# Will this change to a Trainium2 kernel pass its check?

The kernel runs 3 model parts in a row (dcn, ernie, nllbd) on the 8 cores of one Trainium2 chip. It is written with Tile and Bass and kept as a source tree under src/, which a build step joins into one file. The check builds it, runs it in the instruction-level simulator with the race detector on, and compares the outputs with a reference. The source before the change passes.

## The change

~~~diff
--- a/src/common/exchange.py
+++ b/src/common/exchange.py
@@ -21,16 +21,16 @@
         self.sem = dict(zip(landings, cc.sems, strict=True))
         self.arrival: dict[str, float] = {}
         self.rings_free = 0.0
-        self.quiet, self.next_send = 0.0, 0.0
+        self.next_send = 0.0
         self.deferred: list = []
-    def fence(self, behind) -> None:
-        kit = self.kit
-        fence = kit.nc.gpsimd.memset(kit.sb("fence")[:], 0.0)
-        sync = mybir.DependencyInfo(mybir.DependencyClass.Sync, mybir.DependencyReason.DATA)
-        kit.tc.add_manual_dep(fence.ins, behind.ins.name, sync, reason="sends behind a landed exchange")
+    def _touch(self, name: str):
+        some = self.landings[name]
+        while len(some.shape) > 2:
+            some = some[:, 0]
+        return self.kit.nc.gpsimd.tensor_copy(out=self.kit.sb("fence")[:1, :1], in_=some[:1, :1])
     def send_deferred(self) -> None:
         kit, now = self.kit, self.kit.clock.now
-        while self.deferred and (kit.long_done or self.quiet <= now < self.next_send - AHEAD):
+        while self.deferred and (kit.long_done or now < self.next_send - AHEAD):
             name, src, form = self.deferred.pop(0)
             self._send(name, src, form)
     def _send(self, name: str, src, form: dict) -> None:
@@ -46,10 +46,14 @@
             self.send_deferred()
             return
         self._send(name, src, form)
-        if name in self.kit.expected:
-            self.arrival[name] = self.kit.clock.now + self.kit.expected[name]
-        self.quiet = self.arrival[name]
-        self.next_send = self.quiet + self.kit.windows.get(name, 0.0)
+        if name in self.kit.exchanges:
+            took, until = self.kit.exchanges[name]
+            self.arrival[name] = self.kit.clock.now + took
+            self.next_send = self.arrival[name] + until
+            self.kit.event(name, self._touch(name))
+            for send in self.kit.hooks.get(name, []):
+                send()
+            self.send_deferred()
     def gather(self, name: str, src, pattern: str, sizes=None, fill: bool = False) -> None:
         self._broadcast(name, src, fill, repeat=pattern, sizes=sizes)
     def scatter(self, name: str, src, pattern: str, sizes=None, fill: bool = False) -> None:
--- a/src/common/kit.py
+++ b/src/common/kit.py
@@ -16,10 +16,8 @@
         self.arena = Arena(sbuf, psum, slots, stages, SBUF_LIMIT)
         self.stream, self.pipeline = Stream(self, loads), Pipeline(self)
         self.sb, self.ring = self.arena.sb, self.arena.ring
-        self.windows: dict[str, float] = {}
-        self.expected: dict[str, float] = {}
+        self.exchanges: dict[str, tuple] = {}
         self.hooks: dict[str, list] = {}
-        self.landed: list = []
         self.log: list[tuple[str, float]] = []
         self.rank = self.tc.nc.sync.partition_id()
         self.parity = self.rank % 2
@@ -39,13 +37,4 @@
         return self.arena.slots[slot].born in self.entered
     def event(self, name: str, inst=None) -> None:
         self.stream.event(name, inst)
-        if name in self.hooks:
-            self.landed.append((name, inst))
-    def call_hooks(self) -> None:
-        while self.landed:
-            name, inst = self.landed.pop(0)
-            self.net.fence(inst)
-            for send in self.hooks[name]:
-                send()
-        self.net.send_deferred()
 
--- a/src/common/mm.py
+++ b/src/common/mm.py
@@ -9,14 +9,12 @@
     for i, (lhsT, rhs) in enumerate(pairs):
         done.append(nc.tensor.matmul(out, lhsT=lhsT, rhs=rhs, start=first and i == 0, stop=last and i == len(pairs) - 1))
     return done[0]
-def in_units(nc, out, pairs, columns: int, unit: float = 0.9, started=None):
+def in_units(nc, out, pairs, columns: int, unit: float = 0.9):
     pairs = list(pairs)
     step = max(1, round(unit / busy(1, columns)))
     for a in range(0, len(pairs), step):
         part = pairs[a : a + step]
-        first = accumulate(nc, out, part, a == 0, a + step >= len(pairs))
-        if started and a == 0:
-            started(first)
+        accumulate(nc, out, part, a == 0, a + step >= len(pairs))
         yield busy(len(part), columns), 0.0
 def turn(kit, ps, src, rows: int) -> None:
     kit.nc.tensor.transpose(out=ps, in_=src, identity=kit.sb("ident")[:rows, :rows])
@@ -33,9 +31,6 @@
     tokens = ps.shape[0]
     pairs = [(ones[:1, :tokens], row) for row in rows] + [(lhsT(k), weight(k)) for k in range(k_tiles)]
     return accumulate(nc, ps, pairs)
-def scale_rows(kit, weight, k_tiles, gain: str, multiply) -> None:
-    for k in k_tiles:
-        multiply(weight[:, k, :], weight[:, k, :], kit.vec.col(gain, k))
 def warm(kit, microseconds: float) -> None:
     some, n = kit.sb("warm"), 256
     count = int(microseconds / busy(1, n))
--- a/src/common/vectors.py
+++ b/src/common/vectors.py
@@ -47,6 +47,10 @@
         group = self.home[name]
         i = group.at[name] + k
         return self.kit.sb(group.name)[:, i : i + 1]
+    def cols(self, name: str, count: int, tokens: int):
+        group = self.home[name]
+        a = group.at[name]
+        return self.kit.sb(group.name)[:, a : a + count].unsqueeze(2).broadcast_to([P, count, tokens])
     def row(self, name: str, start: int, width: int):
         group = self.home[name]
         a = group.at[name] + start
--- a/src/ernie/enter.py
+++ b/src/ernie/enter.py
@@ -14,14 +14,22 @@
     nc.vector.tensor_tensor(out=ss[:, 0:1], in0=ss[:, 0:1], in1=ss[:, 1:2], op=ALU.add)
     nc.vector.tensor_scalar(out=ss[:, 0:1], in0=ss[:, 0:1], scalar1=1.0 / D, scalar2=EPS, op0=ALU.mult, op1=ALU.add)
     root(kit, ss[:, 0:1], P)
-    yield busy(8, P), 1.0
-    rstd = yield from spread(kit, ring, ss[:, 0:1], kit.sb("ernie.diag")[:], kit.sb("perm32")[:])
-    for part in range(PARTS):
-        cols = slice(part * SHARE, (part + 1) * SHARE)
-        over = rstd[:, cols].unsqueeze(1).broadcast_to([P, KD, SHARE])
-        nc.vector.tensor_tensor(out=kit.sb(f"ernie.hT.{'abc'[part]}")[:], in0=yT[:, :, cols], in1=over, op=ALU.mult)
-        if part == 0:
-            gather(kit, part)
+    gained = kit.sb("ernie.y0g")
+    for cols in (slice(0, SHARE), slice(SHARE, MINE)):
+        over = kit.vec.cols("ernie_g_a", KD, cols.stop - cols.start)
+        nc.vector.tensor_tensor(out=gained[:, :, cols], in0=yT[:, :, cols], in1=over, op=ALU.mult)
+        if cols.start == 0:
+            yield busy(8, P), 1.0
+            rstd = yield from spread(kit, ring, ss[:, 0:1], kit.sb("ernie.diag")[:], kit.sb("perm32")[:])
+            times_rstd(kit, rstd, 0)
+            gather(kit, 0)
+    for part in range(1, PARTS):
+        times_rstd(kit, rstd, part)
+    gather(kit, 1)
+def times_rstd(kit, rstd, part: int) -> None:
+    cols = slice(part * SHARE, (part + 1) * SHARE)
+    over = rstd[:, cols].unsqueeze(1).broadcast_to([P, KD, SHARE])
+    kit.nc.vector.tensor_tensor(out=kit.sb(f"ernie.hT.{'abc'[part]}")[:], in0=kit.sb("ernie.y0g")[:, :, cols], in1=over, op=ALU.mult)
 def gather(kit, part: int) -> None:
     name = "abc"[part]
     kit.net.gather(f"ernie.hT.all.{name}", kit.sb(f"ernie.hT.{name}")[:], "R p k t -> S p R k t", fill=part > 0)
--- a/src/ernie/leave.py
+++ b/src/ernie/leave.py
@@ -4,9 +4,8 @@
     at = lambda name: kit.sb(f"ernie.{name}.{c.name}")
     nc, part, yT, y = kit.nc, at("part.in"), at("yT"), at("y")
     ps = ring.next((P, KD, c.share), F32)
-    landed = lambda inst: kit.event(f"ernie.part.{c.name}", inst)
     pairs = [(kit.sb("ident")[:], part[:, r, :, :]) for r in range(CORES)]
-    yield from in_units(nc, ps[:], pairs, KD * c.share, started=landed)
+    yield from in_units(nc, ps[:], pairs, KD * c.share)
     nc.vector.tensor_tensor(out=yT[:], in0=ps[:], in1=at("x1T")[:], op=ALU.add)
     yield 0.0, 0.8
     back = ring.next((c.share, KD, P), BF16)
--- a/src/ernie/mlp.py
+++ b/src/ernie/mlp.py
@@ -17,9 +17,8 @@
     for m in range(KH):
         ps = ring.next((P, 2, n if 2 * n <= HALF else HALF), F32)[:, :, :n]
         for i, w in enumerate((wg, wu)):
-            landed = (lambda inst: kit.event(f"ernie.h2T.{c.name}", inst)) if m == i == 0 else None
             pairs = [(w[:, k, m * P : (m + 1) * P], every[:, :, k, :]) for k in range(KD)]
-            for unit in in_units(nc, ps[:, i, :], pairs, n, started=landed):
+            for unit in in_units(nc, ps[:, i, :], pairs, n):
                 yield unit
                 settle()
         pending.append((m, ps))
--- a/src/ernie/oproj.py
+++ b/src/ernie/oproj.py
@@ -2,24 +2,23 @@
 from src.common.mm import in_units
 from src.common.norms import end_mean_square, mean_square, spread
 from src.ernie.config import ALL_HEADS, EPS, HEADS
-def run(kit, ring, c, beside=lambda: None):
+def run(kit, ring, c):
     at = lambda name: kit.sb(f"ernie.{name}.{c.name}")
     nc, mix, x1T, h2T = kit.nc, at("mix.in"), at("x1T"), at("h2T")
     wo = [kit.sb(f"ernie.wo.{i}") for i in range(4)]
     ps = ring.next((P, KD, c.share), F32)
     for n in range(KD):
         pairs = [(wo[i // 4][:, i % 4, n * P : (n + 1) * P], mix[:, i // HEADS, i % HEADS, :]) for i in range(ALL_HEADS)]
-        landed = (lambda inst: kit.event(f"ernie.mix.{c.name}", inst)) if n == 0 else None
-        yield from in_units(nc, ps[:, n, :], pairs, max(c.share, 54), started=landed)
+        yield from in_units(nc, ps[:, n, :], pairs, c.share)
     nc.vector.tensor_tensor(out=x1T[:], in0=ps[:], in1=kit.sb("ernie.y0T")[:, :, c.mine], op=ALU.add)
-    beside()
-    yield 0.0, 1.2
+    yield 0.0, 0.9
     ps = ring.next((c.share, 1), F32)
     mean_square(kit, ps[:], x1T[:], at("sq")[:])
     end_mean_square(kit, at("ms")[:], ps[:], EPS)
-    beside()
-    yield 0.3, 1.2
+    gained = at("x1g")
+    nc.vector.tensor_tensor(out=gained[:], in0=x1T[:], in1=kit.vec.cols("ernie_g_m", KD, c.share), op=ALU.mult)
+    yield 0.2, 1.2
     rstd = yield from spread(kit, ring, at("ms")[:], at("diag")[:], kit.sb("ident32")[: c.share, : c.share])
-    nc.vector.tensor_tensor(out=h2T[:], in0=x1T[:], in1=rstd[:].unsqueeze(1).broadcast_to([P, KD, c.share]), op=ALU.mult)
+    nc.vector.tensor_tensor(out=h2T[:], in0=gained[:], in1=rstd[:].unsqueeze(1).broadcast_to([P, KD, c.share]), op=ALU.mult)
     kit.net.gather(f"ernie.h2T.all.{c.name}", h2T[:], "R p k t -> S p R k t", fill=c.fills)
 
--- a/src/ernie/plan.py
+++ b/src/ernie/plan.py
@@ -4,7 +4,7 @@
 from src.common.vectors import Group
 from src.ernie import rope
 from src.ernie.config import A, ALL_HEADS, BLOCKS, C, CHUNKS, HEADS, HIDDEN, MINE, PARTS, QUERIES, TOKENS
-GROUPS = [Group("ernie.cols", {"ernie_g_a": D, "ernie_g_m": D}, "dcn.in", "ernie.norm", "ernie.o.a")]
+GROUPS = [Group("ernie.cols", {"ernie_g_a": D, "ernie_g_m": D}, "dcn.in", "dcn.c2", "ernie.o.c")]
 KH = HIDDEN // P
 WIDE = SHARE * CORES
 def query_slots(q) -> list[Slot]:
@@ -28,6 +28,7 @@
     return [
         Slot(at("mix"), (P, CORES, HEADS, c.share), BF16, first_mix, at("o")),
         Slot(at("x1T"), (P, KD, c.share), F32, at("o"), at("out")),
+        Slot(at("x1g"), (P, KD, c.share), F32, at("o"), at("o")),
         Slot(at("sq"), (P, KD, c.share), BF16, at("o"), at("o")),
         Slot(at("ms"), (c.share, 1), F32, at("o"), at("o")),
         Slot(at("diag"), (c.share, c.share), F32, at("o"), at("o")),
@@ -67,6 +68,7 @@
         Slot("ernie.cosT", (P, TOKENS), BF16, "ernie.norm", qkv),
         Slot("ernie.sinT", (P, TOKENS), BF16, "ernie.norm", qkv),
         Slot("ernie.y0T", (P, KD, MINE), BF16, "ernie.norm", f"ernie.o.{C.name}"),
+        Slot("ernie.y0g", (P, KD, MINE), F32, "ernie.norm", "ernie.norm"),
         Slot("ernie.junk", (P, HALF), BF16, "dcn.c2", "dcn.c2", copies=2),
         Slot("ernie.ss", (P, 2), F32, "dcn.c2", "ernie.norm"),
         Slot("ernie.diag", (P, MINE), F32, "ernie.norm", "ernie.norm"),
--- a/src/ernie/qkv.py
+++ b/src/ernie/qkv.py
@@ -9,17 +9,17 @@
     def of_keys(k: int):
         tokens = every[:, :, k, :]
         return tokens.rearrange("p r (e u) -> p e r u", e=2) if q.part == 0 else tokens
-    def project(weight, rhs, n: int, started=None):
+    def project(weight, rhs, n: int):
         ps = ring.next((P, n), F32)
-        yield from in_units(nc, ps[:], [(weight[:, k, :], rhs(k)) for k in range(KD)], n, started=started)
+        yield from in_units(nc, ps[:], [(weight[:, k, :], rhs(k)) for k in range(KD)], n)
         return ps
     finish = None
-    heads = [(m, wq[:, :, m * P : (m + 1) * P], lambda k: every[:, :, k, q.start : q.start + q.share], q.cols, qT[:, m, q.cols], SCALE) for m in range(HEADS)]
-    keys = [(0, kit.sb("ernie.wk")[:], of_keys, all_cols, kT[:, all_cols], 1.0)]
-    landed = (lambda inst: kit.event(f"ernie.hT.{q.name}", inst)) if q.keys else None
-    for i, (_, weight, rhs, cols, out, scale) in enumerate(keys * q.keys + heads):
+    of_queries = lambda k: every[:, :, k, q.start : q.start + q.share]
+    heads = [(wq[:, :, m * P : (m + 1) * P], of_queries, q.cols, qT[:, m, q.cols], SCALE) for m in range(HEADS)]
+    keys = [(kit.sb("ernie.wk")[:], of_keys, all_cols, kT[:, all_cols], 1.0)]
+    for i, (weight, rhs, cols, out, scale) in enumerate(keys * q.keys + heads):
         n = cols.stop - cols.start
-        ps = yield from project(weight, rhs, n, landed if i == 0 else None)
+        ps = yield from project(weight, rhs, n)
         raw = kit.sb(f"ernie.raw.{q.name}", i)[:, :n]
         nc.scalar.activation(out=raw, in_=ps[:], func=ACT.Copy, scale=scale)
         if finish:
--- a/src/nllbd/enter.py
+++ b/src/nllbd/enter.py
@@ -1,8 +1,9 @@
 from src.common.norms import bn
 from src.nllbd.config import TOKENS
-def run(kit):
+def send(kit):
     kit.net.gather("nllbd.in", kit.sb("ernie.y.a")[:], "R q f -> S (R q) f")
-    first, *_ = [bn(kit, kit.sb("nllbd.in"), TOKENS, "nllbd", part, 2) for part in range(2)]
-    kit.event("nllbd.in", first)
     yield 0.0, 0.0
+def begin(kit) -> None:
+    for part in range(2):
+        bn(kit, kit.sb("nllbd.in"), TOKENS, "nllbd", part, 2)
 
--- a/src/nllbd/residual.py
+++ b/src/nllbd/residual.py
@@ -10,10 +10,8 @@
     for part in range(PARTS):
         a = part * n
         ps = banks[part % 2][:, part // 2 * n : (part // 2 + 1) * n]
-        first = token_major(kit, ps, lambda k: mix[:, k, :], KD, lambda k: weight[:, k, a : a + n], [kit.vec.row(f"nllbd_b_{name}", a, n)])
+        token_major(kit, ps, lambda k: mix[:, k, :], KD, lambda k: weight[:, k, a : a + n], [kit.vec.row(f"nllbd_b_{name}", a, n)])
         nc.vector.tensor_tensor(out=out[:, a : a + n], in0=ps, in1=x[:TOKENS, a : a + n], op=ALU.add)
         bn(kit, out, TOKENS, "nllbd", part, PARTS)
-        if a == 0:
-            kit.event("nllbd.mix.own" if name == "o" else "nllbd.mix.cross", first)
         yield busy(KD + 1, n), 0.0
 
--- a/src/plan.py
+++ b/src/plan.py
@@ -32,12 +32,12 @@
     return [
         *d["c0"], *d["cols"],
         *held("dcn.x", d["d1"][:1]), *d["d1"][1:], *d["d2"][:1], *d["c1"], *d["d2"][1:], *d["d3"], *d["rows"][:1], *d["c2"], *d["rows"][1:],
-        *e["cols"], *e["rope"], *n["vectors"][:1], *n["vectors"][2:], *e["heads"], *n["memory"], *e["out"][:2],
-        *held("ernie.hT.a", e["out"][2:]),
-        *held("ernie.mix.a", n["vectors"][1:2], e["up"], e["down"]),
-        *held("ernie.h2T.a", n["narrow"]),
-        *held("ernie.part.a", n["own"]),
-        *held("nllbd.in", n["cross"], n["mlp"][:1]),
+        *e["cols"], *e["rope"], *n["vectors"][:1], *n["vectors"][2:], *e["heads"], *n["memory"], *e["out"][:1],
+        *held("ernie.hT.all.a", e["out"][1:]),
+        *held("ernie.mix.in.a", n["vectors"][1:2], e["up"], e["down"]),
+        *held("ernie.h2T.all.a", n["narrow"]),
+        *held("ernie.part.in.a", n["own"][:0]),
+        *held("nllbd.in", n["own"], n["cross"], n["mlp"][:1]),
         *held("nllbd.mix.own", n["mlp"][1:]),
     ]
 
--- a/src/schedule.py
+++ b/src/schedule.py
@@ -2,7 +2,7 @@
 from src.common import consts, exchange, outputs
 from src.common.dims import D, SHARE
 from src.common.kit import Kit
-from src.common.mm import scale_rows, warm
+from src.common.mm import warm
 from src.common.vectors import Vectors
 from src.common.weave import Fill, weave
 from src.dcn import cross, deep, pairs, tail
@@ -16,7 +16,7 @@
 from src.nllbd import leave as nllbd_leave
 from src.nllbd import mlp as nllbd_mlp
 OUTPUTS = {"out0": (4, SHARE), "out1.a": (1, SHARE // 2), "out1.e": (1, SHARE // 2), "out1.b": (1, SHARE), "out1.c": (1, SHARE)}
-EXPECTED = {
+EXCHANGES = {
     "ernie.hT.all.a": (9.0, 10.0), "ernie.mix.in.a": (4.5, 7.5), "ernie.h2T.all.a": (5.0, 7.0), "ernie.part.in.a": (5.0, 3.5),
     "nllbd.in": (4.0, 14.0), "nllbd.mix.own": (4.0, 18.0), "nllbd.mix.cross": (4.0, 14.0), "nllbd.hid.all": (9.0, 3.0),
 }
@@ -29,8 +29,8 @@
         with exchange.opened(kit, landings) as kit.net:
             dcn(kit)
             kit.fill = Fill(kit.clock, filling_chain(kit), kit.net.send_deferred)
-            kit.expected, kit.windows = ({name: times[i] for name, times in EXPECTED.items()} for i in range(2))
-            weave(kit.clock, long_chain(kit), kit.fill, lambda us: warm(kit, us), kit.call_hooks, kit.end_long)
+            kit.exchanges = EXCHANGES
+            weave(kit.clock, long_chain(kit), kit.fill, lambda us: warm(kit, us), kit.net.send_deferred, kit.end_long)
             kit.enter("end.fill")
             kit.outputs["out1.c"].send()
             kit.outputs["out1.c"].own()
@@ -76,15 +76,15 @@
     tail.norm(kit)
     rope.double(kit)
     warm(kit, 3.0)
+    kit.vec.turn("ernie.cols", kit.ring(6, 1))
     tail.finish(kit, sums)
 def long_chain(kit):
     high, landed = kit.ring(6, 2), kit.net.landed
     kit.outputs = make_outputs(kit)
     y0, y1a = kit.outputs["out0"], kit.outputs["out1.a"]
     kit.hooks = {
-        "ernie.hT.a": [lambda: ernie_enter.gather(kit, 1)],
-        "ernie.mix.a": [lambda: ernie_enter.gather(kit, 2)],
-        "ernie.h2T.a": [lambda: y0.send(1)],
+        "ernie.mix.in.a": [lambda: ernie_enter.gather(kit, 2)],
+        "ernie.h2T.all.a": [lambda: y0.send(1)],
         "nllbd.in": [lambda: y0.send(1)],
         "nllbd.mix.own": [lambda: y0.send(2), lambda: y1a.send(1)],
     }
@@ -92,9 +92,6 @@
         kit.enter(name)
         yield from chain
     yield from stage("ernie.norm", ernie_enter.run(kit, kit.ring(0, 4)))
-    kit.vec.turn("ernie.cols", kit.ring(6, 1))
-    for name in ("wk", "wq", "wv"):
-        scale_rows(kit, kit.sb(f"ernie.{name}"), range(8), "ernie_g_a", kit.nc.scalar.mul)
     rope.tables(kit, kit.ring(2, 2))
     kit.vec.turn("nllbd.turned", kit.ring(7, 1))
     yield 2.0, 0.0
@@ -104,13 +101,7 @@
     yield from stage("ernie.attn.a", attention.attend(kit, "a", (0,), kit.ring(4, 2), kit.ring(6, 1), kit.ring(7, 1)))
     attention.send(kit, A)
     yield from landed("ernie.mix.in.a", 5.5)
-    to_scale = [(kit.sb(f"ernie.{name}"), k) for name in ("wg", "wu") for k in range(8)]
-    def scale_some(count: int = 4) -> None:
-        for _ in range(min(count, len(to_scale))):
-            weight, k = to_scale.pop(0)
-            scale_rows(kit, weight, [k], "ernie_g_m", kit.nc.vector.tensor_scalar_mul)
-    yield from stage("ernie.o.a", oproj.run(kit, high, A, beside=scale_some))
-    scale_some(16)
+    yield from stage("ernie.o.a", oproj.run(kit, high, A))
     yield from landed("ernie.h2T.all.a", 6.0)
     kit.vec.turn("nllbd.norms", high)
     yield from stage("ernie.up.a", mlp.up(kit, high, A))
@@ -118,8 +109,9 @@
     y0.own()
     yield from landed("ernie.part.in.a", 8.0)
     yield from stage("ernie.out.a", ernie_leave.run(kit, high, A))
-    yield from stage("nllbd.in", nllbd_enter.run(kit))
+    yield from stage("nllbd.in", nllbd_enter.send(kit))
     yield from landed("nllbd.in", 6.0)
+    nllbd_enter.begin(kit)
     yield 0.0, 1.5
     yield from narrow.norm(kit, high, kit.sb("nllbd.in"), "a", parts=2)
     yield from stage("nllbd.qkv", narrow.qkv(kit, high))
~~~

## Review

The change replaces the fence and the landed list with a touch copy issued at once after each send that is not deferred and whose name is in EXCHANGES, and moves the gains from weights to activations. Which stages and rings does src/schedule.py name up to line 80, and in what order do they run?

~~~text
$ cat -n src/schedule.py | sed -n '1,80p'
1	from src import plan
2	from src.common import consts, exchange, outputs
3	from src.common.dims import D, SHARE
4	from src.common.kit import Kit
5	from src.common.mm import scale_rows, warm
6	from src.common.vectors import Vectors
7	from src.common.weave import Fill, weave
8	from src.dcn import cross, deep, pairs, tail
9	from src.dcn import enter as dcn_enter
10	from src.ernie import attention, mlp, oproj, qkv, rope
11	from src.ernie import enter as ernie_enter
12	from src.ernie import leave as ernie_leave
13	from src.ernie.config import A, B, C, QUERIES
14	from src.nllbd import attend, memory, narrow, residual
15	from src.nllbd import enter as nllbd_enter
16	from src.nllbd import leave as nllbd_leave
17	from src.nllbd import mlp as nllbd_mlp
18	OUTPUTS = {"out0": (4, SHARE), "out1.a": (1, SHARE // 2), "out1.e": (1, SHARE // 2), "out1.b": (1, SHARE), "out1.c": (1, SHARE)}
19	EXPECTED = {
20	    "ernie.hT.all.a": (9.0, 10.0), "ernie.mix.in.a": (4.5, 7.5), "ernie.h2T.all.a": (5.0, 7.0), "ernie.part.in.a": (5.0, 3.5),
21	    "nllbd.in": (4.0, 14.0), "nllbd.mix.own": (4.0, 18.0), "nllbd.mix.cross": (4.0, 14.0), "nllbd.hid.all": (9.0, 3.0),
22	}
23	def run(tc, ins, outs) -> None:
24	    with tc.sbuf_pool(name="sbuf", bufs=1) as sbuf, tc.psum_pool(name="psum", bufs=1) as psum, tc.manual_schedule():
25	        kit = Kit(tc, ins, outs, sbuf, psum, plan.STAGES, plan.slots(), plan.loads())
26	        kit.vec = Vectors(kit, plan.GROUPS)
27	        landings = {name: kit.sb(name)[:] for name in plan.LANDINGS}
28	        landings |= {name: outputs.landing(kit, name, *sizes) for name, sizes in OUTPUTS.items()}
29	        with exchange.opened(kit, landings) as kit.net:
30	            dcn(kit)
31	            kit.fill = Fill(kit.clock, filling_chain(kit), kit.net.send_deferred)
32	            kit.expected, kit.windows = ({name: times[i] for name, times in EXPECTED.items()} for i in range(2))
33	            weave(kit.clock, long_chain(kit), kit.fill, lambda us: warm(kit, us), kit.call_hooks, kit.end_long)
34	            kit.enter("end.fill")
35	            kit.outputs["out1.c"].send()
36	            kit.outputs["out1.c"].own()
37	            nllbd_leave.finish(kit)
38	            kit.outputs["out1.c"].finish(fence=True)
39	        kit.enter("end")
40	        print("LOG", kit.clock.now, [(n, round(t, 1)) for n, t in kit.log])
41	def make_outputs(kit) -> dict:
42	    y0, ya, yb, yc = (kit.sb(name) for name in ("dcn.y", "ernie.y.a", "ernie.y.b", "ernie.y.c"))
43	    half, out = SHARE // 2, lambda name, *args, **more: outputs.Output(kit, name, *args, **more)
44	    every = [
45	        out("out0", y0[:], 0, 0, blocks=4, pieces=4),
46	        out("out1.a", ya[:], 1, 0, part=(1, 2)),
47	        out("out1.e", yb[:half, :], 1, 0, part=(0, 2)),
48	        out("out1.b", yb[half:, :], 1, 1),
49	        out("out1.c", yc[:], 1, 2),
50	    ]
51	    return {o.name: o for o in every}
52	def dcn(kit) -> None:
53	    consts.make(kit)
54	    dcn_enter.load(kit)
55	    kit.enter("dcn.in")
56	    warm(kit, 5.0)
57	    turns = kit.ring(2, 4)
58	    dcn_enter.turned(kit, turns, 0)
59	    kit.enter("dcn.c0")
60	    tiles = cross.start(kit, kit.ring(0, 2))
61	    dcn_enter.turned(kit, turns, 1)
62	    dcn_enter.own_channels(kit)
63	    kit.vec.turn("dcn.cols", kit.ring(6, 1))
64	    cross.run(kit, 0, tiles)
65	    kit.enter("dcn.d1")
66	    deep.first(kit, kit.ring(2, 4))
67	    kit.enter("dcn.d2")
68	    sums = deep.start_second(kit, kit.ring(2, 2))
69	    kit.enter("dcn.c1")
70	    cross.run(kit, 1, pairs.banks(kit.ring(0, 2), 4))
71	    deep.second(kit, sums)
72	    kit.enter("dcn.d3")
73	    sums = deep.last(kit, kit.ring(4, 4))
74	    kit.enter("dcn.c2")
75	    tail.cross(kit, kit.ring(0, 4))
76	    tail.norm(kit)
77	    rope.double(kit)
78	    warm(kit, 3.0)
79	    tail.finish(kit, sums)
80	def long_chain(kit):
~~~

Those lines showed stages and rings: dcn holds sums from ring(4, 4) until tail.finish, and the change puts a turn on ring(6, 1) between. How do src/common/arena.py's slots and rings place bytes and banks?

~~~text
$ cat -n src/common/arena.py | sed -n '1,80p'
1	from dataclasses import dataclass
2	from src.common.dims import BANK, BANKS, P, size_of
3	ALIGN = 32
4	MARGINS = ((16.0, 20.0), (12.0, 15.0), (8.0, 15.0), (5.0, 12.0), (1.0, 10.0))
5	@dataclass(frozen=True)
6	class Stage:
7	    name: str
8	    start: float
9	    end: float
10	    fills: bool = False
11	@dataclass(frozen=True)
12	class Slot:
13	    name: str
14	    shape: tuple
15	    dtype: object
16	    born: str
17	    dies: str
18	    copies: int = 1
19	    @property
20	    def stride(self) -> int:
21	        n = size_of(self.dtype)
22	        for d in self.shape[1:]:
23	            n *= d
24	        return -(-n // ALIGN) * ALIGN
25	    @property
26	    def nbytes(self) -> int:
27	        return self.stride * self.copies
28	def place(slots: list[Slot], stages: list[Stage], margins=MARGINS[-1]) -> tuple[dict[str, int], int]:
29	    near, far = margins
30	    at = {s.name: (i, s) for i, s in enumerate(stages)}
31	    life = {}
32	    for s in slots:
33	        (a, born), (b, dies) = at[s.born], at[s.dies]
34	        assert s.name not in life and born.start <= dies.end, s.name
35	        life[s.name] = (a, born, b, dies)
36	    def before(x, y) -> bool:
37	        (_, _, end, dies), (start, born, _, _) = x, y
38	        if dies.fills == born.fills:
39	            return end < start and dies.end + near <= born.start
40	        return dies.end + far <= born.start
41	    def apart(x, y) -> bool:
42	        return before(x, y) or before(y, x)
43	    done: list[tuple[int, int, tuple]] = []
44	    offsets = {}
45	    for slot in sorted(slots, key=lambda s: (-s.nbytes, life[s.name][0], life[s.name][2])):
46	        mine = life[slot.name]
47	        busy = sorted((lo, hi) for lo, hi, other in done if not apart(mine, other))
48	        start = 0
49	        for lo, hi in busy:
50	            if start + slot.nbytes <= lo:
51	                break
52	            start = max(start, hi)
53	        offsets[slot.name] = start
54	        done.append((start, start + slot.nbytes, mine))
55	    return offsets, max(hi for _, hi, _ in done)
56	class Ring:
57	    def __init__(self, arena: "Arena", first: int, count: int):
58	        assert first + count <= BANKS
59	        self.arena, self.first, self.count, self.turn = arena, first, count, 0
60	    def next(self, shape, dtype, name: str = "ps"):
61	        nbytes = size_of(dtype)
62	        for d in shape[1:]:
63	            nbytes *= d
64	        wide = -(-nbytes // BANK)
65	        if self.turn % self.count + wide > self.count:
66	            self.turn = 0
67	        bank = self.first + self.turn % self.count
68	        self.turn = (self.turn + wide) % self.count
69	        return self.arena.bank(bank, shape, dtype, name)
70	class Arena:
71	    def __init__(self, sbuf, psum, slots: list[Slot], stages: list[Stage], limit: int):
72	        self.sbuf, self.psum = sbuf, psum
73	        self.slots = {s.name: s for s in slots}
74	        for margins in MARGINS:
75	            self.offsets, self.total = place(slots, stages, margins)
76	            if self.total <= limit:
77	                break
78	        assert self.total <= limit, f"the plan takes {self.total} bytes of a partition, {limit} are there"
79	        self.tiles: dict[tuple[str, int], object] = {}
80	    def sb(self, name: str, copy: int = 0):
~~~

Hazards: PSUM bank 6 shared with sums, bytes of the new slots y0g and x1g, remote writes that lost the quiet guard, and a Pool engine blocked by a touch. The slots and loads decide the bytes hazard. What stages, loads and landings does src/plan.py list?

~~~text
$ cat -n src/plan.py | sed -n '1,80p'
1	from dataclasses import replace
2	from src.common import consts
3	from src.common.arena import Stage
4	from src.dcn import plan as dcn
5	from src.ernie import plan as ernie
6	from src.nllbd import plan as nllbd
7	LONG = [
8	    ("dcn.in", 0, 8), ("dcn.c0", 8, 13), ("dcn.d1", 12, 22), ("dcn.d2", 21, 36), ("dcn.c1", 25, 36),
9	    ("dcn.d3", 35, 40), ("dcn.c2", 39, 52), ("ernie.norm", 51, 59), ("nllbd.mem", 56, 66), ("ernie.qkv.a", 63, 71),
10	    ("ernie.attn.a", 68, 80), ("ernie.o.a", 77, 93), ("ernie.up.a", 90, 97), ("ernie.down.a", 94, 107),
11	    ("ernie.out.a", 104, 109), ("nllbd.in", 106, 123), ("nllbd.qkv", 120, 124), ("nllbd.attn", 121, 135),
12	    ("nllbd.o", 132, 140), ("nllbd.cq", 137, 145), ("nllbd.cattn", 142, 156), ("nllbd.co", 153, 161),
13	    ("nllbd.up", 158, 179), ("nllbd.down", 176, 181), ("nllbd.out", 178, 207), ("end", 206, 207),
14	]
15	FILL = [
16	    ("ernie.qkv.e", 71, 76), ("ernie.attn.e", 73, 79), ("ernie.qkv.b", 76, 92), ("ernie.attn.b", 89, 104),
17	    ("nllbd.ckv", 101, 109), ("ernie.qkv.c", 106, 115), ("ernie.o.b", 112, 128), ("ernie.attn.c", 125, 149),
18	    ("ernie.up.b", 146, 168), ("ernie.down.b", 165, 173), ("ernie.o.c", 170, 184), ("ernie.out.b", 181, 189),
19	    ("ernie.up.c", 186, 197), ("ernie.down.c", 194, 206), ("ernie.out.c", 203, 209), ("end.fill", 206, 207),
20	]
21	STAGES = [Stage(*s) for s in LONG] + [Stage(*s, fills=True) for s in FILL]
22	FIRST, LAST = "dcn.in", "end"
23	GROUPS = [*dcn.GROUPS, *ernie.GROUPS, *nllbd.GROUPS]
24	LANDING = "dcn.in"
25	LANDINGS = [s.name for s in (*dcn.landings(LANDING), *ernie.landings(LANDING), *nllbd.landings(LANDING))]
26	def slots():
27	    shared = [*consts.slots(FIRST, LAST, "ernie.qkv.c", "ernie.norm"), *(slot for group in GROUPS for slot in group.slots())]
28	    return shared + dcn.slots() + dcn.landings(LANDING) + ernie.slots() + ernie.landings(LANDING) + nllbd.slots() + nllbd.landings(LANDING)
29	def loads():
30	    d, e, n = dcn.loads(), ernie.loads(), nllbd.loads()
31	    held = lambda event, *groups: [replace(load, after=event) for group in groups for load in group]
32	    return [
33	        *d["c0"], *d["cols"],
34	        *held("dcn.x", d["d1"][:1]), *d["d1"][1:], *d["d2"][:1], *d["c1"], *d["d2"][1:], *d["d3"], *d["rows"][:1], *d["c2"], *d["rows"][1:],
35	        *e["cols"], *e["rope"], *n["vectors"][:1], *n["vectors"][2:], *e["heads"], *n["memory"], *e["out"][:2],
36	        *held("ernie.hT.a", e["out"][2:]),
37	        *held("ernie.mix.a", n["vectors"][1:2], e["up"], e["down"]),
38	        *held("ernie.h2T.a", n["narrow"]),
39	        *held("ernie.part.a", n["own"]),
40	        *held("nllbd.in", n["cross"], n["mlp"][:1]),
41	        *held("nllbd.mix.own", n["mlp"][1:]),
42	    ]
~~~

Landings are born at dcn.in, so no earlier slot lies under a remote write. The bank 6 hazard needs the definition of sums. In src/dcn/deep.py, which tiles does last return, and in which banks of ring(4, 4) do they lie?

~~~text
$ cat -n src/dcn/deep.py | sed -n '1,80p'
1	from src.common.dims import ACT, F32, HALF, KD, P
2	from src.common.mm import accumulate
3	from src.dcn.config import WHO
4	from src.dcn.pairs import banks, begin, crossed, fills
5	from src.dcn.plan import KH, KO
6	def _relu(kit, name: str, tiles: list, filling, out, bias: str, sources: list) -> None:
7	    def empty(i: int):
8	        for j in range(2):
9	            n = 2 * i + j
10	            last = kit.nc.scalar.activation(out=out[:, :, n, :], in_=tiles[i][:, j], func=ACT.Relu, bias=kit.vec.col(bias, n), scale=1.0)
11	        return last
12	    kit.pipeline.run(name, kit.nc.scalar, filling, empty, [*sources, out, kit.sb("dcn.cols"), *tiles])
13	def first(kit, ring) -> None:
14	    xT, out = kit.sb("dcn.xT"), kit.sb("dcn.h1T")
15	    weights = [kit.sb(f"dcn.d1.{half}") for half in range(2)]
16	    tiles = banks(ring, KH)
17	    def filling():
18	        for i, tile in enumerate(tiles):
19	            w, n0 = weights[i // 2], 2 * (i % 2)
20	            terms = [(lambda n, k=k: w[:, k, (n0 + n) * P : (n0 + n + 1) * P], xT[:, :, k, :]) for k in range(KD)]
21	            yield from fills(kit, [tile], terms)
22	    _relu(kit, "dcn_d1", tiles, filling(), out, "dcn_b_d1", [xT, *weights])
23	    kit.net.swap_pairs("dcn.h1T.other", crossed(out))
24	def _second(kit, part: int) -> list:
25	    w, hidden = kit.sb(f"dcn.d2.{part}"), kit.sb(("dcn.h1T", "dcn.h1T.other")[part])
26	    return [(lambda n, k=k: w[:, k, n * P : (n + 1) * P], hidden[:, :, k, :]) for k in range(KH)]
27	def start_second(kit, ring) -> list:
28	    tiles = banks(ring, KO)
29	    begin(kit, tiles, _second(kit, 0))
30	    return tiles
31	def second(kit, tiles: list) -> None:
32	    touched = [kit.sb("dcn.h1T.other"), kit.sb("dcn.d2.1")]
33	    _relu(kit, "dcn_d2", tiles, fills(kit, tiles, _second(kit, 1), starts=False), kit.sb("dcn.h2T"), "dcn_b_d2", touched)
34	def last(kit, ring) -> list:
35	    nc, h2T, out = kit.nc, kit.sb("dcn.h2T"), kit.sb("dcn.sum.out")
36	    own = []
37	    for who in reversed(range(WHO)):
38	        for half in range(2):
39	            cols = slice(half * HALF, (half + 1) * HALF)
40	            ps = ring.next((P, HALF), F32)
41	            pairs = [(h2T[:, who, k, :], kit.sb(f"dcn.d3.{half}")[:, k, :]) for k in range(KO)]
42	            if who:
43	                accumulate(nc, ps[:], pairs)
44	                copy = nc.vector.tensor_copy if half else nc.scalar.copy
45	                copy(out=out[:, cols], in_=ps[:])
46	            else:
47	                rows = [kit.vec.row(name, half * HALF, HALF) for name in ("dcn_b_n", "dcn_b_d3")]
48	                accumulate(nc, ps[:], [(kit.sb("ones")[:1, :], row) for row in rows] + pairs, last=False)
49	                own.append(ps)
50	        if who:
51	            kit.net.swap_pairs("dcn.sum.in", [(lambda landing: landing, out[:])])
52	    return own
~~~

tail.finish reads sums after the inserted turn. Which tiles do tail.cross, tail.norm and tail.finish in src/dcn/tail.py read and write?

~~~text
$ cat -n src/dcn/tail.py | sed -n '1,80p'
1	from concourse import bass
2	from src.common.dims import ACT, ALU, F32, HALF, P
3	from src.common.mm import accumulate, token_major
4	from src.common.norms import bn, bn_end
5	from src.dcn.config import EPS
6	from src.dcn.plan import KO
7	HALVES = [slice(half * HALF, (half + 1) * HALF) for half in range(2)]
8	def cross(kit, ring) -> None:
9	    nc, x, x3, n = kit.nc, kit.sb("dcn.x"), kit.sb("dcn.x3"), HALF // 2
10	    own, other = kit.sb("dcn.x2T")[:, 0], kit.sb("dcn.x2T.other")
11	    x2T = lambda k: own[:, k, :] if k < KO else other[:, k - KO, :]
12	    back = ring.next((P, 2, KO, P), F32)
13	    products = [ring.next((P, 2, n), F32) for _ in HALVES]
14	    for k in range(KO):
15	        accumulate(nc, back[:, 0, k, :], [(x2T(k), kit.sb("ident")[:])])
16	    for quarter in range(4):
17	        half, part = divmod(quarter, 2)
18	        cols, within = slice(quarter * n, (quarter + 1) * n), slice(part * n, (part + 1) * n)
19	        ps, w = products[quarter % 2][:, half, :], kit.sb(f"dcn.c2.{half}")
20	        token_major(kit, ps, x2T, 2 * KO, lambda k: w[:, k, within], [kit.vec.row("dcn_b_c2", quarter * n, n)])
21	        nc.vector.tensor_tensor(out=x3[:, cols], in0=ps, in1=x[:, cols], op=ALU.mult)
22	        if quarter == 0:
23	            for k in range(KO):
24	                accumulate(nc, back[:, 1, k, :], [(x2T(KO + k), kit.sb("ident")[:])])
25	        which = kit.parity_dve if half == 0 else 1 - kit.parity_dve
26	        turned = back[:, bass.ds(which, 1), 2 * part : 2 * part + 2, :].rearrange("p h a b -> p (h a b)")
27	        nc.vector.tensor_tensor(out=x3[:, cols], in0=x3[:, cols], in1=turned, op=ALU.add)
28	        bn(kit, x3, P, "dcn", quarter, 4)
29	def norm(kit) -> None:
30	    mean, _ = bn_end(kit, P, "dcn", EPS, 4)
31	    for cols in HALVES:
32	        x3 = kit.sb("dcn.x3")[:, cols]
33	        kit.nc.vector.scalar_tensor_tensor(out=x3, in0=x3, scalar=mean, in1=kit.sb("dcn.gain")[:, cols], op0=ALU.subtract, op1=ALU.mult)
34	def finish(kit, sums) -> None:
35	    nc, x3, y, ident = kit.nc, kit.sb("dcn.x3"), kit.sb("dcn.y"), kit.sb("ident")
36	    for half, (cols, ps) in enumerate(zip(HALVES, sums)):
37	        accumulate(nc, ps[:], [(ident[:], kit.sb("dcn.sum.in")[:, cols])], first=False)
38	        nc.vector.scalar_tensor_tensor(out=y[:, cols], in0=x3[:, cols], scalar=kit.sb("dcn.rstd")[:], in1=ps[:], op0=ALU.mult, op1=ALU.add)
39	        junk, total = kit.sb("ernie.junk", half)[:], kit.sb("ernie.ss")[:, half : half + 1]
40	        if half:
41	            nc.vector.scalar_tensor_tensor(out=junk, in0=y[:, cols], scalar=1.0, in1=y[:, cols], op0=ALU.mult, op1=ALU.mult, accum_out=total)
42	        else:
43	            nc.scalar.activation(out=junk, in_=y[:, cols], func=ACT.Square, accum_out=total)
~~~

The turn and the new cols helper depend on groups, their births and their offsets. How does src/common/vectors.py hold, turn and free a group?

~~~text
$ cat -n src/common/vectors.py | sed -n '1,70p'
1	from dataclasses import dataclass
2	from src.common.arena import Slot
3	from src.common.dims import BF16, F32, P
4	from src.common.stream import Load
5	@dataclass(frozen=True)
6	class Group:
7	    name: str
8	    vectors: dict
9	    born: str
10	    turned: str
11	    dies: str
12	    @property
13	    def unit(self) -> int:
14	        return P if self.turned else 1
15	    @property
16	    def at(self) -> dict[str, int]:
17	        places, place = {}, 0
18	        for name, length in self.vectors.items():
19	            places[name] = place
20	            place += length // self.unit
21	        return places
22	    @property
23	    def size(self) -> int:
24	        return sum(self.vectors.values()) // self.unit
25	    def slots(self) -> list[Slot]:
26	        if not self.turned:
27	            return [Slot(self.name, (1, self.size), BF16, self.born, self.dies)]
28	        raw = Slot(f"{self.name}.raw", (self.size, P), BF16, self.born, self.turned)
29	        return [raw, Slot(self.name, (P, self.size), F32, self.turned, self.dies)]
30	    def load(self) -> Load:
31	        def part(name: str):
32	            a, n = self.at[name], self.vectors[name] // self.unit
33	            if self.turned:
34	                return lambda tile: tile[a : a + n, :], lambda kit: kit.ins[name].rearrange("(k p) -> k p", p=P)
35	            return lambda tile: tile[:, a : a + n], lambda kit: kit.ins[name].unsqueeze(0)
36	        return Load(f"{self.name}.raw" if self.turned else self.name, tuple(part(name) for name in self.vectors))
37	class Vectors:
38	    def __init__(self, kit, groups: list[Group]):
39	        self.kit, self.groups = kit, {g.name: g for g in groups}
40	        self.home = {name: g for g in groups for name in g.vectors}
41	    def turn(self, group: str, ring) -> None:
42	        kit, n = self.kit, self.groups[group].size
43	        ps = ring.next((P, n), BF16)
44	        kit.nc.tensor.transpose(out=ps[:], in_=kit.sb(f"{group}.raw")[:], identity=kit.sb("ident")[:n, :n])
45	        kit.nc.vector.tensor_copy(out=kit.sb(group)[:], in_=ps[:])
46	    def col(self, name: str, k: int):
47	        group = self.home[name]
48	        i = group.at[name] + k
49	        return self.kit.sb(group.name)[:, i : i + 1]
50	    def row(self, name: str, start: int, width: int):
51	        group = self.home[name]
52	        a = group.at[name] + start
53	        return self.kit.sb(group.name)[:, a : a + width]
~~~

deep.last takes four tiles in turn from ring(4, 4) (lines 34-52) and returns those of who 0; if WHO is 2, they would likely lie in banks 6 and 7, bank 6 under the inserted turn. How does src/common/arena.py's bank function allocate a bank?

~~~text
$ cat -n src/common/arena.py | sed -n '78,125p'
78	        assert self.total <= limit, f"the plan takes {self.total} bytes of a partition, {limit} are there"
79	        self.tiles: dict[tuple[str, int], object] = {}
80	    def sb(self, name: str, copy: int = 0):
81	        slot = self.slots[name]
82	        copy %= slot.copies
83	        if (name, copy) not in self.tiles:
84	            offset = self.offsets[name] + copy * slot.stride
85	            tile = self.sbuf.tile(list(slot.shape), slot.dtype, offset=offset, name=f"{name.replace('.', '_')}_{copy}")
86	            self.tiles[name, copy] = tile
87	        return self.tiles[name, copy]
88	    def bank(self, bank: int, shape, dtype, name: str):
89	        assert shape[0] <= P
90	        return self.psum.tile(list(shape), dtype, offset=bank * BANK, name=name)
91	    def ring(self, first: int, count: int) -> Ring:
92	        return Ring(self, first, count)
~~~

The bank count of sums hangs on the constants. Which values do WHO, HALF, BANK, BANKS, P, KD, SHARE, and MINE have in src?

~~~text
$ grep -rnE '\b(WHO|HALF|BANK|BANKS|P|KD|D|KO|SHARE|MINE|CORES|PARTS|TOKENS)\b.* = [^\[]*[0-9A-Z]|^def size_of' src
src/ernie/config.py:3:PARTS = 3
src/ernie/config.py:4:MINE = PARTS * SHARE
src/ernie/config.py:5:TOKENS = CORES * MINE
src/nllbd/config.py:1:TOKENS = 96
src/nllbd/residual.py:5:PARTS = 4
src/dcn/config.py:1:TOKENS = 128
src/dcn/config.py:5:WHO = 2
src/dcn/plan.py:7:KO, KH = OWN // P, HIDDEN // P
src/common/dims.py:2:P = 128
src/common/dims.py:3:CORES = 8
src/common/dims.py:5:SHARE = 32
src/common/dims.py:7:D = 1024
src/common/dims.py:8:KD = D // P
src/common/dims.py:9:BANK = 2048
src/common/dims.py:10:BANKS = 8
src/common/dims.py:11:HALF = 512
src/common/dims.py:18:def size_of(dtype) -> int:
~~~

arena.bank places each PSUM tile at bank * 2048; with WHO 2, sums are in banks 6 and 7, so the inserted turn takes the first bytes of sums[0] while tail.finish still accumulates there. Which pages in docs say what Tile does when a tile at an offset meets a live tile, under the manual_schedule of src/schedule.py?

~~~text
$ grep -rnE '(pool\.tile|\boffset=[A-Za-z0-9]|offset=N|explicit offset|live together|manual_schedule)' docs
(library or docs, not printed)
~~~

grep pointed to docs/trainium-docs/programming-models/02-tile.md lines 48 to 61, where overlapping tiles at offsets get waits on the tiles written earlier. What happens there when an earlier tile is still used after the later tile's first write?

~~~text
$ cat -n docs/trainium-docs/programming-models/02-tile.md | sed -n '44,72p'
(library or docs, not printed)
~~~

The same file's line 184 describes manual_schedule as issue in written order on each engine. Do lines 178 to 215 say how a wait that points forward in that order ends, as a build refusal or otherwise?

~~~text
$ cat -n docs/trainium-docs/programming-models/02-tile.md | sed -n '178,215p'
(library or docs, not printed)
~~~

02-tile.md answered: the first write to a tile placed by offset waits for the last use of older tiles sharing its bytes, and under manual_schedule an instruction whose pool slot can be freed only by one further down on its own engine ends the compile with the deadlock message. In src/common/mm.py, what do accumulate and warm write, and in which bank is warm's tile?

~~~text
$ cat -n src/common/mm.py | sed -n '1,60p'
1	from src.common.dims import F32, HALF, P
2	CYCLE = 1 / 1950
3	LEAST = 0.026
4	WARM_BANK = 5
5	def busy(count: int, columns: int) -> float:
6	    return count * max(LEAST, columns * CYCLE)
7	def accumulate(nc, out, pairs, first: bool = True, last: bool = True):
8	    done, pairs = [], list(pairs)
9	    for i, (lhsT, rhs) in enumerate(pairs):
10	        done.append(nc.tensor.matmul(out, lhsT=lhsT, rhs=rhs, start=first and i == 0, stop=last and i == len(pairs) - 1))
11	    return done[0]
12	def in_units(nc, out, pairs, columns: int, unit: float = 0.9, started=None):
13	    pairs = list(pairs)
14	    step = max(1, round(unit / busy(1, columns)))
15	    for a in range(0, len(pairs), step):
16	        part = pairs[a : a + step]
17	        first = accumulate(nc, out, part, a == 0, a + step >= len(pairs))
18	        if started and a == 0:
19	            started(first)
20	        yield busy(len(part), columns), 0.0
21	def turn(kit, ps, src, rows: int) -> None:
22	    kit.nc.tensor.transpose(out=ps, in_=src, identity=kit.sb("ident")[:rows, :rows])
23	def channel_major(kit, ring, weight, k_tiles: int, n_tiles: int, rhs, tokens: int, evict, per_bank: int = 0) -> None:
24	    per_bank = per_bank or max(1, HALF // tokens)
25	    for n0 in range(0, n_tiles, per_bank):
26	        ps = ring.next((P, per_bank, tokens), F32)
27	        for n in range(n0, min(n0 + per_bank, n_tiles)):
28	            accumulate(kit.nc, ps[:, n - n0, :], [(weight(k, n), rhs(k)) for k in range(k_tiles)])
29	        for n in range(n0, min(n0 + per_bank, n_tiles)):
30	            evict(n, ps[:, n - n0, :])
31	def token_major(kit, ps, lhsT, k_tiles: int, weight, rows=()):
32	    nc, ones = kit.nc, kit.sb("ones")
33	    tokens = ps.shape[0]
34	    pairs = [(ones[:1, :tokens], row) for row in rows] + [(lhsT(k), weight(k)) for k in range(k_tiles)]
35	    return accumulate(nc, ps, pairs)
36	def scale_rows(kit, weight, k_tiles, gain: str, multiply) -> None:
37	    for k in k_tiles:
38	        multiply(weight[:, k, :], weight[:, k, :], kit.vec.col(gain, k))
39	def warm(kit, microseconds: float) -> None:
40	    some, n = kit.sb("warm"), 256
41	    count = int(microseconds / busy(1, n))
42	    if count > 0:
43	        ps = kit.arena.bank(WARM_BANK, (P, n), F32, "ps_warm")
44	        accumulate(kit.nc, ps[:], [(some[:, :P], some[:])] * count)
~~~

Warm writes bank 5 (mm.py line 4), not 6. Memory for y0g and x1g stays open. Bank 6 is decided by read lines: WHO is 2, ring(4, 4) gives sums[0] bank 6, and the turn lies before tail.finish. Does the check end in that deadlock?

## Verdict

1. The change moves the turn of ernie.cols from behind ernie.norm to before tail.finish(kit, sums) in src/schedule.py, still on ring(6, 1).
2. deep.last (lines 34-52) takes four F32 tiles of 512 columns, 2048 bytes or one bank each, from ring(4, 4). WHO is 2, so who 1 gets banks 4 and 5 and who 0 gets 6 and 7; the latter are returned as sums, with their accumulation open.
3. Before, tail.finish (lines 36-38) read both sums ahead of the turn. Now the turn's transpose (vectors.py lines 43-44) writes bank 6 between the two uses. Warm is on bank 5 (mm.py line 4) and tail.cross on ring(0, 4).
4. 02-tile.md lines 48 and 184: the first write to a tile placed by offset waits for the last use of older tiles sharing its bytes, and under manual_schedule without engines=, as in src/schedule.py line 24, PE issues in written order. The transpose waits for finish's matmul and its vector read, but that matmul stands behind it on PE: deadlock in the build.
5. Remote writes: landings are born at dcn.in (src/plan.py line 24), so no earlier slot lies below them.
6. Open: the plan's total with y0g and x1g (its assertion comes first), and Pool stalls behind the touches. Both weigh less than step 4.

Forecast: deadlock.

## The check

~~~text
tile_stack_dcn_ernie_nllbd.py: 41 modules, 1704 lines
E   concourse.bass_interp.DeadlockException: Deadlock detected!
E   Tile ps_3909 (needed by I-3910, InstMatmult from src/common/vectors.py:44) is waiting for a slot of tag 'offset=12288 bytes=2048 bufs=1 align_bytes=32' of pool 'psum' (bufs=1); all of that tag's slots are held by ps_3776.
E   If the tiles on a line above must be live at the same time, raise bufs= for their tag or give some of them another tag.
E   If tiles on the same bytes must be live at the same time, give one of them other bytes, for example with offset= or a larger ring window.
Core 0 deadlocked waiting for tile slot ps_3909 (space=PSUM, bytes=262144, tag=Some("offset=12288 bytes=2048 bufs=1 align_bytes=32_psum_98")) in I-3910
(cores stuck: [0]; every core's waits and its program are in check.log)
1 failed
~~~

## Finding the cause

The result confirmed the deadlock: ps_3909 from vectors.py line 44 waits for offset 12288, which is 6 * 2048, held by ps_3776. What is the exact text of the turn's line now in src/schedule.py, and which stages precede it?

~~~text
$ cat -n src/schedule.py | sed -n '66,112p'
66	    deep.first(kit, kit.ring(2, 4))
67	    kit.enter("dcn.d2")
68	    sums = deep.start_second(kit, kit.ring(2, 2))
69	    kit.enter("dcn.c1")
70	    cross.run(kit, 1, pairs.banks(kit.ring(0, 2), 4))
71	    deep.second(kit, sums)
72	    kit.enter("dcn.d3")
73	    sums = deep.last(kit, kit.ring(4, 4))
74	    kit.enter("dcn.c2")
75	    tail.cross(kit, kit.ring(0, 4))
76	    tail.norm(kit)
77	    rope.double(kit)
78	    warm(kit, 3.0)
79	    kit.vec.turn("ernie.cols", kit.ring(6, 1))
80	    tail.finish(kit, sums)
81	def long_chain(kit):
82	    high, landed = kit.ring(6, 2), kit.net.landed
83	    kit.outputs = make_outputs(kit)
84	    y0, y1a = kit.outputs["out0"], kit.outputs["out1.a"]
85	    kit.hooks = {
86	        "ernie.mix.in.a": [lambda: ernie_enter.gather(kit, 2)],
87	        "ernie.h2T.all.a": [lambda: y0.send(1)],
88	        "nllbd.in": [lambda: y0.send(1)],
89	        "nllbd.mix.own": [lambda: y0.send(2), lambda: y1a.send(1)],
90	    }
91	    def stage(name: str, chain):
92	        kit.enter(name)
93	        yield from chain
94	    yield from stage("ernie.norm", ernie_enter.run(kit, kit.ring(0, 4)))
95	    rope.tables(kit, kit.ring(2, 2))
96	    kit.vec.turn("nllbd.turned", kit.ring(7, 1))
97	    yield 2.0, 0.0
98	    yield from stage("nllbd.mem", memory.turned(kit, kit.ring(0, 4)))
99	    yield from landed("ernie.hT.all.a")
100	    yield from stage("ernie.qkv.a", qkv.run(kit, kit.ring(4, 4), QUERIES["a"]))
101	    yield from stage("ernie.attn.a", attention.attend(kit, "a", (0,), kit.ring(4, 2), kit.ring(6, 1), kit.ring(7, 1)))
102	    attention.send(kit, A)
103	    yield from landed("ernie.mix.in.a", 5.5)
104	    yield from stage("ernie.o.a", oproj.run(kit, high, A))
105	    yield from landed("ernie.h2T.all.a", 6.0)
106	    kit.vec.turn("nllbd.norms", high)
107	    yield from stage("ernie.up.a", mlp.up(kit, high, A))
108	    yield from stage("ernie.down.a", mlp.down(kit, high, A))
109	    y0.own()
110	    yield from landed("ernie.part.in.a", 8.0)
111	    yield from stage("ernie.out.a", ernie_leave.run(kit, high, A))
112	    yield from stage("nllbd.in", nllbd_enter.send(kit))
~~~

The turn needs a bank whose earlier tile is used up. In check.log, which lines name ps_3776 or ps_3909?

~~~text
$ grep -rnE 'ps_3776|ps_3909' check.log
28594:Core 0 deadlocked waiting for tile slot ps_3909 (space=PSUM, bytes=262144, tag=Some("offset=12288 bytes=2048 bufs=1 align_bytes=32_psum_98")) in instruction I-3910
48712:E   Tile ps_3909 (needed by I-3910, InstMatmult from src/common/vectors.py:44) is waiting for a slot of tag 'offset=12288 bytes=2048 bufs=1 align_bytes=32' of pool 'psum' (bufs=1); all of that tag's slots are held by ps_3776.
~~~

Line 79 of src/schedule.py holds the turn, ahead of tail.finish at line 80; check.log line 28594 has I-3910 waiting for the tile slot ps_3909. In deep.last the tile of bank 4 is emptied by a scalar copy. Does the kernel pass with the turn in bank 4?

The message names ps_3909, written by the transpose at src/common/vectors.py line 44, which waits for offset 12288 = 6 * 2048, that is bank 6, held by ps_3776. The change put kit.vec.turn("ernie.cols", kit.ring(6, 1)) at src/schedule.py line 79, one line before tail.finish(kit, sums). The sums come from deep.last on ring(4, 4): who 1 fills banks 4 and 5, who 0 fills 6 and 7, and the latter stay open (last=False) until tail.finish adds dcn.sum.in. PE issues in written order, so the transpose waits for a release that only tail.finish, behind it on PE, brings. Bank 4 was emptied by the copy in deep.last, and tail.cross uses ring(0, 4), warm bank 5, so bank 4 is free there.

~~~diff
--- a/src/schedule.py
+++ b/src/schedule.py
@@ -76,7 +76,7 @@
     tail.norm(kit)
     rope.double(kit)
     warm(kit, 3.0)
-    kit.vec.turn("ernie.cols", kit.ring(6, 1))
+    kit.vec.turn("ernie.cols", kit.ring(4, 1))
     tail.finish(kit, sums)
 def long_chain(kit):
     high, landed = kit.ring(6, 2), kit.net.landed
~~~

The build's deadlock should go, since the last use of the bank 4 tile lies ahead of the turn in program order. The kernel likely then builds and passes; what stays unproved is the order of sends and loads behind the touches on Pool.

~~~text
tile_stack_dcn_ernie_nllbd.py: 41 modules, 1704 lines
Relative error of output 0 in the simulator: 3.301e-03
Relative error of output 1 in the simulator: 4.395e-03
Relative error of output 2 in the simulator: 5.439e-03
1 passed
~~~

## Why

In src/schedule.py the change put kit.vec.turn("ernie.cols", kit.ring(6, 1)) one line ahead of tail.finish(kit, sums). deep.last had left sums in banks 6 and 7 of ring(4, 4), with their accumulation open. The transpose at src/common/vectors.py line 44 therefore needed bank 6 (offset 12288) while ps_3776 held it, and the matmul of tail.finish that still uses sums[0] came after it in the written order on PE. Tile's scheduler stopped the build there, with ps_3909 waiting for the slot. The run with ring(4, 1) in that one line, and nothing else altered, passed. The turn of ernie.cols failed in bank 6 between deep.last and tail.finish; it held in bank 6 after tail.finish, as in the source before the change, and in bank 4 ahead of tail.finish.

Read before the verdict: src/schedule.py:1-80, src/common/arena.py:1-80, src/plan.py:1-80, src/dcn/deep.py:1-80, src/dcn/tail.py:1-80, src/common/vectors.py:1-70, src/common/arena.py:78-125, docs/trainium-docs/programming-models/02-tile.md:44-72, docs/trainium-docs/programming-models/02-tile.md:178-215, src/common/mm.py:1-60.
